# Will this change to a Trainium2 kernel pass its check?

The kernel runs 3 model parts in a row (fnetl, yuan, dsdec) on the 8 cores of one Trainium2 chip. It is written with Tile and Bass and kept as a source tree under src/, which a build step joins into one file. The check builds it, runs it in the instruction-level simulator with the race detector on, and compares the outputs with a reference. The source before the change passes.

## The change

~~~diff
--- a/src/common/exchange.py
+++ b/src/common/exchange.py
@@ -12,6 +12,8 @@
     return Part(src, dst, dict(repeat="R p f -> S p R f"))
 def scatter(src, dst):
     return Part(src, dst, dict(rearrange="R p S f -> S p R f"))
+def scatter_tokens(src, dst):
+    return Part(src, dst, dict(rearrange="R (S b) c -> S (b R) c"))
 def scatter_rows(src, dst):
     return Part(src, dst, dict(rearrange="R (S h) c -> S R h c"))
 def to_root(src, dst, slot):
--- a/src/common/plan.py
+++ b/src/common/plan.py
@@ -31,7 +31,6 @@
     "COS2": ("K", 2400, (128, 320), bf),
     "SIN2": ("K", 3040, (128, 320), bf),
     "M3": ("K", 3680, (128, 128), bf),
-    "M3S": ("K", 3936, (128, 64), bf),
     "STAT": ("K", 4064, (128, 64), f32),
     "LNR": ("K", 4320, (128, 160), f32),
     "GCR": ("K", 4960, (3, 512), bf),
@@ -125,8 +124,9 @@
     "HID3": ("W9", 1344, (128, 6, 24), bf),
     "Y2R0": ("W11", 0, (128, 1024), bf),
     "Y2R1": ("W11", 2048, (128, 1024), bf),
-    "QS": ("W13", 0, (128, 8, 36), bf),
-    "GQ": ("W13", 576, (128, 8, 36), bf),
+    "QS": ("OUT", 0, (24, 1224), bf),
+    "GQ": ("OUT", 2464, (24, 1224), bf),
+    "KT": ("W13", 0, (128, 3), bf),
     "GC": ("OUT", 6144, (24, 2, 512), bf),
     "GCT": ("W13", 1152, (128, 2, 4, 24), bf),
     "QB": ("W13", 1920, (128, 4, 24), bf),
--- a/src/dsdec/config.py
+++ b/src/dsdec/config.py
@@ -7,7 +7,8 @@
 HID = 5472 // 8
 FT = [(128 * m, min(128, HID - 128 * m)) for m in range(6)]
 SCALE = 0.072168784
-ROW = 36
+HEAD_ROW = LATENT + TURNED
+ROW = 2 * HEAD_ROW + DOWN
 ALL = ("core_a", "core_b", "hbm")
 SPEC = {
     "dsdec_w_q": (None, ALL),
--- a/src/dsdec/new_token.py
+++ b/src/dsdec/new_token.py
@@ -1,21 +1,34 @@
 from concourse import mybir
 from src.common.layout import cols
-from src.dsdec.config import DOWN, KC, LATENT, MINE
+from src.dsdec.config import B, DOWN, HEAD_ROW, KC, LATENT, MINE
 ACTF, ALU, BF = mybir.ActivationFunctionType, mybir.AluOpType, mybir.dt.bfloat16
-def latent_row(kit, rows_bank):
+FIRST = 7 * DOWN
+def latent_row(kit, first_bank, rest_bank):
     nc, a, pe, act, dve = kit.nc, kit.arena, kit.pe, kit.act, kit.dve
-    rows = a.bank(rows_bank, 576, rows=MINE, dtype=BF)
+    down = a["GQ"][:, 2 * HEAD_ROW :]
+    first, rest = a.bank(first_bank, FIRST, rows=MINE), a.bank(rest_bank, DOWN, rows=MINE)
     for r in range(8):
-        ins = nc.tensor.transpose(rows[:, DOWN * r : DOWN * r + DOWN], a["GQ"][:DOWN, r, 30:33], a["CB"][:DOWN, :DOWN])
+        out = first[:, DOWN * r : DOWN * r + DOWN] if r < 7 else rest
+        ins = nc.tensor.matmul(out, a["CB"][:B, r:B:8], down, start=True, stop=True)
     pe.hold(nc.scalar, pe.tick(ins))
-    total, log, rate = (a["STAT"][:MINE, 48 + j : 49 + j] for j in range(3))
-    act.tick(nc.scalar.activation(a["DR"][:MINE, :LATENT], rows[:, :LATENT], ACTF.Square, accum_out=total))
-    act.chain()
-    act.tick(nc.scalar.activation(log, total, ACTF.Ln, bias=a["EPS"][:MINE], scale=1.0 / LATENT))
+    total, log, rate = a["STAT"][:MINE, 48:50], a["STAT"][:MINE, 50:51], a["STAT"][:MINE, 51:52]
+    pieces = ((slice(0, FIRST), first), (slice(FIRST, LATENT), rest[:, : LATENT - FIRST]))
+    for j, (at, piece) in enumerate(pieces):
+        act.tick(nc.scalar.activation(a["DR"][:MINE, at], piece, ACTF.Square, accum_out=total[:, j : j + 1]))
+    act.hold(nc.vector)
+    dve.hold(nc.scalar, dve.tick(nc.vector.tensor_reduce(rate, total, mybir.AxisListType.X, ALU.add)))
+    act.tick(nc.scalar.activation(log, rate, ACTF.Ln, bias=a["EPS"][:MINE], scale=1.0 / LATENT))
     act.chain()
     act.hold(nc.vector, act.tick(nc.scalar.activation(rate, log, ACTF.Exp, scale=-0.5)))
-    lat = a["LNB"][:MINE, :]
-    return dve.tick(nc.vector.scalar_tensor_tensor(lat, rows[:, :LATENT], rate, a["GCR"][:, :], ALU.mult, ALU.mult))
+    for at, piece in pieces:
+        ins = nc.vector.scalar_tensor_tensor(a["LNB"][:MINE, at], piece, rate, a["GCR"][:, at], ALU.mult, ALU.mult)
+    return dve.tick(ins)
+def key_column(kit, bank):
+    nc, a, pe, dve = kit.nc, kit.arena, kit.pe, kit.dve
+    out = a.bank(bank, B, rows=64, dtype=BF)
+    key = a["GQ"][:, 2 * HEAD_ROW + DOWN - 64 :]
+    pe.hold(nc.vector, pe.tick(nc.tensor.transpose(out, key, a["CB"][:B, :B])))
+    return dve.tick(nc.vector.tensor_copy(a["KT"][:64, :], out[:, 7:B:8]))
 def turned(kit, made, turned_bank, key_bank):
     nc, a, pe, dve = kit.nc, kit.arena, kit.pe, kit.dve
     dve.hold(nc.tensor, made)
@@ -23,7 +36,7 @@
     for k in range(KC):
         nc.tensor.transpose(out[:, 4 * k : 4 * k + 3], a["LNB"][:MINE, cols(k)], a["CB"][:MINE, :MINE])
     key = a.bank(key_bank, MINE, rows=64)
-    ins = nc.tensor.matmul(key, a["M3S"][:DOWN, :], a["GQ"][:DOWN, 7, 30:33], start=True, stop=True)
+    ins = nc.tensor.matmul(key, a["M3"][:64, 0:64], a["KT"][:64, :], start=True, stop=True)
     pe.hold(nc.vector, pe.tick(ins))
     nc.vector.tensor_copy(a["LNT"][:, 0:KC, :], out.rearrange("p (k b) -> p k b", b=4)[:, :, 0:3])
     return dve.tick(nc.vector.tensor_copy(a["LNT"][:64, KC, :], key))
--- a/src/dsdec/stage_attend.py
+++ b/src/dsdec/stage_attend.py
@@ -1,9 +1,26 @@
 from concourse import mybir
 from src.common.constants import BLOCKS
 from src.dsdec import new_token
-from src.dsdec.config import KC, MINE, TILES
+from src.dsdec.config import B, HEAD_ROW, KC, MINE, TILES
 ACTF, ALU, AX, BF = mybir.ActivationFunctionType, mybir.AluOpType, mybir.AxisListType, mybir.dt.bfloat16
 ROWS = 96
+def place_queries(kit, banks):
+    nc, a, pe, act, dve = kit.nc, kit.arena, kit.pe, kit.act, kit.dve
+    out = []
+    for head in range(2):
+        turned = a.bank(banks[head], (KC + 1) * B, dtype=BF).rearrange("p (k t) -> p k t", t=B)
+        for k in range(KC + 1):
+            rows = 128 if k < KC else 64
+            first = HEAD_ROW * head + 128 * k
+            ins = nc.tensor.transpose(turned[:rows, k, :], a["GQ"][:, first : first + rows], a["CB"][:B, :B])
+        line, engine = (act, nc.scalar) if head else (dve, nc.vector)
+        copy = nc.scalar.copy if head else nc.vector.tensor_copy
+        pe.hold(engine, pe.tick(ins))
+        place = a["QP"][:, :, :, 0:16].rearrange("p k b (r h) -> p k b r h", h=2)[:, :, :, :, head]
+        copy(place[:, 0:KC], turned[:, 0:KC, :].rearrange("p k (b r) -> p k b r", b=MINE))
+        last = copy(place[:64, KC], turned[:64, KC, :].rearrange("p (b r) -> p b r", b=MINE))
+        out.append((line, line.tick(last)))
+    return out
 def scores(kit, half):
     nc, a = kit.nc, kit.arena
     cols = slice(512 * half, 512 * half + 512)
@@ -77,14 +94,14 @@
     nc, a, pe, act, dve = kit.nc, kit.arena, kit.pe, kit.act, kit.dve
     with kit.section("dsdec_attend") as s:
         kit.warm(s, 4, 1)
-        got = a["GQ"][:, :, 0:30].rearrange("p r (k h) -> p k r h", h=2)
-        queries = a["QP"][:, :, :, 0:16].rearrange("p k b (r h) -> p (k b) r h", h=2)
-        placed = dve.tick(nc.vector.tensor_copy(queries, got))
-        row = new_token.latent_row(kit, 5)
-        kit.stream.feed(until="WU3", after=(pe, pe.n))
-        dve.hold(nc.tensor, placed)
+        placed = place_queries(kit, (0, 1))
+        new_token.latent_row(kit, 5, 6)
+        made = new_token.key_column(kit, 7)
+        kit.stream.feed(until="WD3", after=(pe, pe.n))
+        for line, count in placed:
+            line.hold(nc.tensor, count)
         counts = [scores(kit, 0)]
-        turned = new_token.turned(kit, row, 7, 3)
+        turned = new_token.turned(kit, made, 7, 3)
         counts.append(scores(kit, 1))
         dve.hold(nc.tensor, turned)
         counts.append(new_score(kit))
@@ -94,8 +111,8 @@
         act.tick(nc.scalar.mul(a["CTX"][:ROWS, :], a.bank(6, 512, rows=ROWS), rate))
         s.ends(act, a["CTX"])
         s.last()
-        s.ends(pe, *a.get("QP", "LATT", "ROTT", "GQ", "CB", "LNB", "M3S", "LNT", "PR", "PD", "PRT", "LAT"))
-        s.ends(act, *a.get("DR", "STAT", "EPS", "PR", "PRT"))
-        s.ends(dve, *a.get("GQ", "QP", "LNB", "GCR", "LNT", "STAT", "PR", "PD", "PRT", "CB"))
+        s.ends(pe, *a.get("QP", "LATT", "ROTT", "GQ", "CB", "LNB", "M3", "KT", "LNT", "PR", "PD", "PRT", "LAT"))
+        s.ends(act, *a.get("QP", "DR", "STAT", "EPS", "PR", "PRT"))
+        s.ends(dve, *a.get("QP", "KT", "LNB", "GCR", "LNT", "STAT", "PR", "PD", "PRT", "CB"))
         s.ends_all(pe, act, dve)
 
--- a/src/dsdec/stage_cache.py
+++ b/src/dsdec/stage_cache.py
@@ -1,7 +1,6 @@
 from concourse import mybir
 from src.common.constants import IDENT, TURN_D
 from src.common.layout import cols
-from src.common.stream import Load
 from src.dsdec.config import KC, TILES
 ALU, BF = mybir.AluOpType, mybir.dt.bfloat16
 def turn_tiles(kit, banks, jobs):
@@ -22,24 +21,18 @@
 def prepare_weights(kit):
     nc, a, pe, act, dve = kit.nc, kit.arena, kit.pe, kit.act, kit.dve
     with kit.section("dsdec_prepare") as s:
-        nc.vector.memset(a["M3S"][:], 0.0)
         nc.vector.memset(a["QP"][:], 0.0)
-        dve.tick(nc.vector.memset(a["QS"][:], 0.0))
-        s.ends(dve, a["QS"])
         turn = nc.vector.tensor_scalar_mul(a["M3"][:64, 64:128], a["CB"][:64, TURN_D : TURN_D + 64], a["TURN3"][:64, 1:2])
         dve.tick(turn)
         dve.chain()
         m3, cos = a["M3"][:64, 0:64], a["TURN3"][:64, 0:1]
-        rotation = nc.vector.scalar_tensor_tensor(m3, a["CB"][:64, IDENT : IDENT + 64], cos, a["M3"][:64, 64:128], ALU.mult, ALU.add)
-        dve.hold(nc.scalar, dve.tick(rotation))
-        kit.stream.aside(nc.scalar, [Load("M3S", a["M3S"], a["M3S"][8:72, :], m3)])
-        s.at(kit.stream.side, kit.stream.side_count, (a["M3"],))
+        dve.tick(nc.vector.scalar_tensor_tensor(m3, a["CB"][:64, IDENT : IDENT + 64], cos, a["M3"][:64, 64:128], ALU.mult, ALU.add))
         jobs = [(a["WUKT"][:, h, :], [a["WUK"][:, k, 128 * h : 128 * h + 128] for k in range(KC)], 128) for h in range(2)]
         turn_tiles(kit, (0, 1, 2, 3), jobs + sequence_jobs(kit, 0))
         s.last()
         s.ends(pe, *a.get("WUK", "LAT", "ROT", "CB"))
         s.ends(act, *a.get("WUKT", "LATT", "ROTT"))
-        s.ends(dve, *a.get("WUKT", "LATT", "ROTT", "QP", "M3", "M3S", "TURN3"))
+        s.ends(dve, *a.get("WUKT", "LATT", "ROTT", "QP", "M3", "TURN3"))
         s.ends_all(pe, act, dve)
 def sequence_jobs(kit, b):
     a, jobs = kit.arena, []
--- a/src/dsdec/stage_enter.py
+++ b/src/dsdec/stage_enter.py
@@ -14,7 +14,7 @@
             x = a["X3T"][:, half * part : half * part + half, :]
             line.tick(copy(x, total.rearrange("p (m t) -> p m t", m=half)))
             s.ends(line, a["X3T"])
-        kit.stream.feed(16.5, after=(pe, pe.n))
+        kit.stream.feed(32.5, after=(pe, pe.n))
         s.last()
         s.ends(pe, a["CB"])
         s.ends_all(pe, act, dve)
--- a/src/dsdec/stage_ffn.py
+++ b/src/dsdec/stage_ffn.py
@@ -9,7 +9,6 @@
         ident, total = a["CB"][:, :128], a.bank(0, KD * B)
         nc.tensor.matmul(total, ident, a["X3T"][:], start=True, stop=False)
         kit.warm(s, 5, 4)
-        kit.stream.feed(until="WD3", after=(pe, pe.n))
         dve.tick(zero_tail(nc.vector, a["HID3"]))
         for r in range(8):
             ins = nc.tensor.matmul(total, ident, a["GO"][:, r, :], start=False, stop=r == 7)
@@ -42,7 +41,6 @@
             made = dve.tick(nc.vector.tensor_tensor(a["HID3"][:rows, m, :], a["SG3"][:rows, m, :], factor, MULT))
         s.ends(pe, a["H3T"])
         dve.hold(nc.tensor, made)
-        kit.stream.hold(nc.tensor, "WD3")
         for part in range(2):
             out = a.bank(3 + part, KD // 2 * B).rearrange("p (m t) -> p m t", m=KD // 2)
             for m in range(KD // 2):
--- a/src/dsdec/stage_queries.py
+++ b/src/dsdec/stage_queries.py
@@ -1,13 +1,7 @@
 from concourse import mybir
 from src.dsdec import small_norm
-from src.dsdec.config import B, DOWN, KC, KD, SCALE
+from src.dsdec.config import B, DOWN, HEAD_ROW, KD, LATENT, SCALE
 ACTF = mybir.ActivationFunctionType
-def contract(kit, out, weights, first, count, moving):
-    for k in range(KD):
-        ins = kit.nc.tensor.matmul(out, weights[:, k, first : first + count], moving[:, k, :], start=k == 0, stop=k == KD - 1)
-    return ins
-def by_owner(block, b=3):
-    return block.rearrange("p k (s b) -> p k s b", b=b)
 def run(kit):
     nc, a, pe, act, dve = kit.nc, kit.arena, kit.pe, kit.act, kit.dve
     with kit.section("dsdec_queries") as s:
@@ -16,31 +10,33 @@
         dve.hold(nc.tensor, small_norm.run(kit, x3, "dsdec_g_a", a.bank(7, B), squared=squared))
         heads = a.bank(0, 4 * B).rearrange("p (j t) -> p j t", j=4)
         for j, (first, count) in enumerate(((0, 128), (192, 128), (128, 64), (320, 64))):
-            ins = contract(kit, heads[:count, j, :], a["WQ3"], first, count, h)
+            for k in range(KD):
+                w = a["WQ3"][:, k, first : first + count]
+                ins = nc.tensor.matmul(heads[:count, j, :], w, h[:, k, :], start=k == 0, stop=k == KD - 1)
         pe.hold(nc.scalar, pe.tick(ins))
         nc.scalar.copy(a["QB"][:, 0:2, :], heads[:, 0:2, :])
         raw = act.tick(nc.scalar.copy(a["QB"][:64, 2:4, :], heads[:64, 2:4, :]))
-        down = a.bank(1, B, rows=DOWN)
-        pe.hold(nc.vector, pe.tick(contract(kit, down, a["WKV"], 0, DOWN, h)))
-        dve.tick(nc.vector.tensor_copy(a["QS"][:DOWN, :, 30:33], down.rearrange("p (s b) -> p s b", b=3)))
+        down = a.bank(1, DOWN, rows=B)
+        for k in range(KD):
+            ins = nc.tensor.matmul(down, h[:, k, :], a["WKV"][:, k, :], start=k == 0, stop=k == KD - 1)
+        pe.hold(nc.vector, pe.tick(ins))
+        row = a["QS"]
+        dve.tick(nc.vector.tensor_copy(row[:, 2 * HEAD_ROW :], down))
         act.hold(nc.tensor, raw)
         for head in range(2):
-            latent = a.bank(2 + head, KC * B).rearrange("p (k t) -> p k t", k=KC)
-            for k in range(KC):
-                ins = nc.tensor.matmul(latent[:, k, :], a["WUKT"][:, head, 128 * k : 128 * k + 128], a["QB"][:, head, :], start=True, stop=True)
+            latent = a.bank(2 + head, LATENT, rows=B)
+            ins = nc.tensor.matmul(latent, a["QB"][:, head, :], a["WUKT"][:, head, :], start=True, stop=True)
             line, engine = (dve, nc.vector) if head else (act, nc.scalar)
             scaled = nc.vector.tensor_scalar_mul if head else nc.scalar.mul
             pe.hold(engine, pe.tick(ins))
-            out = a["QS"][:, :, 0:24].rearrange("p s (k b h) -> p k s b h", k=KC, h=2)[:, :, :, :, head]
-            line.tick(scaled(out, by_owner(latent), SCALE))
-        turned = a.bank(4, 2 * B, rows=64).rearrange("p (h t) -> p h t", h=2)
+            line.tick(scaled(row[:, HEAD_ROW * head : HEAD_ROW * head + LATENT], latent, SCALE))
+        turned = a.bank(4, 128, rows=B).rearrange("p (h e) -> p h e", h=2)
         for head in range(2):
-            ins = nc.tensor.matmul(turned[:, head, :], a["M3"][:64, 0:64], a["QB"][:64, 2 + head, :], start=True, stop=True)
+            ins = nc.tensor.matmul(turned[:, head, :], a["QB"][:64, 2 + head, :], a["M3"][:64, 0:64], start=True, stop=True)
         pe.hold(nc.scalar, pe.tick(ins))
-        out = a["QS"][:64, :, 24:30].rearrange("p s (b h) -> p h s b", h=2)
-        act.tick(nc.scalar.mul(out, by_owner(turned), SCALE))
-        s.ends(act, a["QS"])
-        s.ends(dve, a["QS"])
+        act.tick(nc.scalar.mul(row[:, : 2 * HEAD_ROW].rearrange("p (h c) -> p h c", h=2)[:, :, LATENT:], turned, SCALE))
+        s.ends(act, row)
+        s.ends(dve, row)
         s.last()
         s.ends(pe, *a.get("SQ3", "ONES_B", "H3T", "WQ3", "WKV", "WUKT", "QB", "M3"))
         s.ends(act, *a.get("X3T", "SQ3", "LNR", "EPS", "QB"))
--- a/src/schedule.py
+++ b/src/schedule.py
@@ -1,5 +1,5 @@
 from concourse import mybir
-from src.common.exchange import gather, scatter, scatter_rows, to_root
+from src.common.exchange import gather, scatter, scatter_rows, scatter_tokens, to_root
 from src.common.kit import Kit
 from src.dsdec import config as dsdec_config
 from src.dsdec import loads as dsdec_loads
@@ -59,7 +59,7 @@
     stage_cache.turn_sequence(kit, 2)
     stage_enter.run(kit)
     stage_queries.run(kit)
-    send(scatter(a["QS"][:], a["GQ"][:]))
+    send(scatter_tokens(a["QS"][:], a["GQ"][:]))
     stage_finish.run(kit)
     stage_attend.run(kit)
     send(*(scatter_rows(a["CTX"][32 * b : 32 * b + 16, :], a["GC"][8 * b : 8 * b + 8]) for b in range(3)))
~~~

## Review

The diff moves QS and GQ from W13 to OUT, adds KT at the start of W13 and drops M3S in src/common/plan.py. Which tiles share the bytes of OUT there, and how large are the regions OUT and W13?

~~~text
$ cat -n src/common/plan.py | sed -n '1,80p'
1	from concourse import mybir
2	bf, f32 = mybir.dt.bfloat16, mybir.dt.float32
3	REGIONS = {
4	    "K": 7552,
5	    "A": 44032,
6	    "B": 32768,
7	    "C": 24576,
8	    "D": 16384,
9	    "F": 27648,
10	    "H": 12288,
11	    "OUT": 10240,
12	    "IN": 10240,
13	    "W1": 2560,
14	    "W2": 6144,
15	    "W6": 4864,
16	    "W7": 1280,
17	    "W8": 1280,
18	    "W9": 1664,
19	    "W11": 4096,
20	    "W12": 768,
21	    "W13": 2304,
22	}
23	PLACES = {
24	    "CB": ("K", 0, (128, 640), bf),
25	    "ONES_B": ("K", 1280, (128, 128), bf),
26	    "IDF": ("K", 1536, (128, 128), f32),
27	    "VECB": ("K", 2048, (128, 108), bf),
28	    "YGA": ("K", 2272, (128, 16), f32),
29	    "EPS": ("K", 2336, (128, 1), f32),
30	    "TURN3": ("K", 2368, (128, 2), bf),
31	    "COS2": ("K", 2400, (128, 320), bf),
32	    "SIN2": ("K", 3040, (128, 320), bf),
33	    "M3": ("K", 3680, (128, 128), bf),
34	    "M3S": ("K", 3936, (128, 64), bf),
35	    "STAT": ("K", 4064, (128, 64), f32),
36	    "LNR": ("K", 4320, (128, 160), f32),
37	    "GCR": ("K", 4960, (3, 512), bf),
38	    "QP": ("K", 5984, (128, 5, 3, 32), bf),
39	    "MASK": ("K", 7488, (128, 1), f32),
40	    "ZERO": ("K", 6976, (128, 256), bf),
41	    "X": ("A", 0, (128, 5, 1024), bf),
42	    "CD": ("A", 10240, (128, 8, 1024), bf),
43	    "SD": ("A", 26624, (128, 8, 1024), bf),
44	    "CT": ("C", 0, (128, 2, 640), bf),
45	    "X1R": ("C", 0, (128, 8, 80), f32),
46	    "CTT": ("C", 2560, (128, 5, 160), bf),
47	    "PT": ("C", 4160, (128, 8, 2, 80), bf),
48	    "XO": ("C", 6720, (128, 1024), bf),
49	    "TABF": ("C", 8768, (128, 512), f32),
50	    "VECR": ("C", 10816, (128, 128), bf),
51	    "CSN": ("C", 11584, (128, 2, 3, 128), bf),
52	    "Y0R": ("C", 13120, (128, 1024), bf),
53	    "H1": ("C", 15360, (128, 4, 640), bf),
54	    "WU1": ("D", 0, (128, 8, 512), bf),
55	    "WD1": ("D", 8192, (128, 4, 1024), bf),
56	    "FOLD": ("H", 0, (128, 4, 256), bf),
57	    "VS": ("W1", 0, (128, 8, 80), f32),
58	    "CV": ("W2", 0, (128, 8, 80), f32),
59	    "SQ": ("W2", 2560, (128, 8, 80), bf),
60	    "X1B0": ("W2", 3840, (128, 4, 80), bf),
61	    "X1B1": ("W2", 4480, (128, 4, 80), bf),
62	    "VB": ("W7", 0, (128, 8, 80), bf),
63	    "Y0T": ("W8", 0, (128, 8, 80), bf),
64	    "Y0G": ("F", 0, (80, 8, 1024), bf),
65	    "OUT0": ("OUT", 0, (128, 8, 320), bf),
66	    "OUT1": ("OUT", 5120, (128, 8, 320), bf),
67	    "IN0": ("IN", 0, (128, 8, 320), bf),
68	    "IN1": ("IN", 5120, (128, 8, 320), bf),
69	    "WG": ("A", 0, (128, 16, 688), bf),
70	    "WU": ("A", 22016, (128, 16, 688), bf),
71	    "WQ": ("B", 0, (128, 16, 256), bf),
72	    "WK": ("B", 8192, (128, 16, 256), bf),
73	    "WV": ("B", 16384, (128, 16, 256), bf),
74	    "WO": ("B", 24576, (128, 2, 2048), bf),
75	    "WDN": ("C", 0, (128, 6, 2048), bf),
76	    "ZN": ("W12", 0, (128, 8, 40), bf),
77	    "GZ": ("IN", 0, (128, 8, 320), bf),
78	    "GZC": ("IN", 5120, (128, 8, 320), bf),
79	    "PTT": ("D", 0, (128, 2, 3, 320), bf),
80	    "V": ("D", 3840, (128, 3, 256), bf),
~~~

OUT holds 10240 bytes and W13 holds 2304; OUT0 fills OUT from 0 to 5120, where QS and GQ now go, and OUT1 lies from 5120. The rest of the table is open. Which later tiles share OUT, W13 and the bytes of DR?

~~~text
$ cat -n src/common/plan.py | sed -n '81,160p'
81	    "P": ("D", 5376, (128, 2, 3, 320), bf),
82	    "QK": ("D", 9216, (128, 4, 320), bf),
83	    "AB": ("D", 11776, (128, 2, 2, 320), bf),
84	    "MIX": ("D", 14336, (128, 2, 320), bf),
85	    "X2": ("W1", 0, (128, 16, 40), f32),
86	    "HT": ("W2", 0, (128, 16, 40), f32),
87	    "SQ2": ("W2", 2560, (128, 16, 40), bf),
88	    "H2T0": ("W2", 3840, (128, 8, 40), bf),
89	    "H2T1": ("W2", 4480, (128, 8, 40), bf),
90	    "HID": ("W6", 0, (128, 6, 320), bf),
91	    "SG": ("W9", 0, (128, 2, 320), bf),
92	    "Y1T": ("W8", 0, (128, 16, 40), bf),
93	    "Y1R": ("W11", 0, (128, 2048), bf),
94	    "XM": ("W11", 0, (128, 16, 24), bf),
95	    "P24": ("W7", 0, (128, 2, 8, 24), bf),
96	    "WG3": ("A", 0, (128, 16, 684), bf),
97	    "WU3": ("A", 21888, (128, 16, 684), bf),
98	    "LATT": ("B", 0, (128, 4, 3, 1024), bf),
99	    "ROTT": ("B", 24576, (128, 3, 1024), bf),
100	    "WQ3": ("D", 0, (128, 16, 384), bf),
101	    "WKV": ("D", 12288, (128, 16, 72), bf),
102	    "LAT": ("F", 0, (128, 3, 8, 512), bf),
103	    "ROT": ("F", 24576, (128, 3, 8, 64), bf),
104	    "WUK": ("H", 0, (128, 4, 256), bf),
105	    "WUV": ("H", 2048, (128, 4, 256), bf),
106	    "WUKT": ("B", 30720, (128, 2, 512), bf),
107	    "WO3": ("H", 4096, (128, 2, 2048), bf),
108	    "GX0": ("W2", 0, (128, 8, 192), bf),
109	    "GX1": ("W2", 3072, (128, 8, 192), bf),
110	    "X3T": ("W12", 0, (128, 16, 24), bf),
111	    "GO": ("OUT", 0, (128, 8, 384), bf),
112	    "X4": ("W1", 0, (128, 16, 24), f32),
113	    "HT3": ("W2", 0, (128, 16, 24), f32),
114	    "DR": ("W2", 0, (128, 576), f32),
115	    "SQ3": ("W2", 2560, (128, 16, 24), bf),
116	    "H3T": ("W2", 3840, (128, 16, 24), bf),
117	    "PR": ("W6", 0, (128, 1040), bf),
118	    "PRT": ("W6", 2080, (128, 9, 96), bf),
119	    "CTX": ("W6", 3808, (128, 512), bf),
120	    "OS": ("W7", 0, (128, 16, 24), bf),
121	    "Y2T": ("W8", 0, (128, 16, 24), bf),
122	    "SG3": ("W9", 0, (128, 6, 24), f32),
123	    "FS0": ("W9", 576, (128, 8, 24), bf),
124	    "FS1": ("W9", 960, (128, 8, 24), bf),
125	    "HID3": ("W9", 1344, (128, 6, 24), bf),
126	    "Y2R0": ("W11", 0, (128, 1024), bf),
127	    "Y2R1": ("W11", 2048, (128, 1024), bf),
128	    "QS": ("W13", 0, (128, 8, 36), bf),
129	    "GQ": ("W13", 576, (128, 8, 36), bf),
130	    "GC": ("OUT", 6144, (24, 2, 512), bf),
131	    "GCT": ("W13", 1152, (128, 2, 4, 24), bf),
132	    "QB": ("W13", 1920, (128, 4, 24), bf),
133	    "MX3": ("W13", 2112, (128, 2, 24), bf),
134	    "LNT": ("W13", 2208, (128, 5, 3), bf),
135	    "PD": ("W13", 2240, (128, 3), bf),
136	    "LNB": ("D", 14592, (128, 512), bf),
137	}
~~~

The diff rewrites latent_row in src/dsdec/new_token.py with waits on act, dve and pe lines. What do its present lines wait on, and where is the chain between the activations?

~~~text
$ cat -n src/dsdec/new_token.py | sed -n '1,40p'
1	from concourse import mybir
2	from src.common.layout import cols
3	from src.dsdec.config import DOWN, KC, LATENT, MINE
4	ACTF, ALU, BF = mybir.ActivationFunctionType, mybir.AluOpType, mybir.dt.bfloat16
5	def latent_row(kit, rows_bank):
6	    nc, a, pe, act, dve = kit.nc, kit.arena, kit.pe, kit.act, kit.dve
7	    rows = a.bank(rows_bank, 576, rows=MINE, dtype=BF)
8	    for r in range(8):
9	        ins = nc.tensor.transpose(rows[:, DOWN * r : DOWN * r + DOWN], a["GQ"][:DOWN, r, 30:33], a["CB"][:DOWN, :DOWN])
10	    pe.hold(nc.scalar, pe.tick(ins))
11	    total, log, rate = (a["STAT"][:MINE, 48 + j : 49 + j] for j in range(3))
12	    act.tick(nc.scalar.activation(a["DR"][:MINE, :LATENT], rows[:, :LATENT], ACTF.Square, accum_out=total))
13	    act.chain()
14	    act.tick(nc.scalar.activation(log, total, ACTF.Ln, bias=a["EPS"][:MINE], scale=1.0 / LATENT))
15	    act.chain()
16	    act.hold(nc.vector, act.tick(nc.scalar.activation(rate, log, ACTF.Exp, scale=-0.5)))
17	    lat = a["LNB"][:MINE, :]
18	    return dve.tick(nc.vector.scalar_tensor_tensor(lat, rows[:, :LATENT], rate, a["GCR"][:, :], ALU.mult, ALU.mult))
19	def turned(kit, made, turned_bank, key_bank):
20	    nc, a, pe, dve = kit.nc, kit.arena, kit.pe, kit.dve
21	    dve.hold(nc.tensor, made)
22	    out = a.bank(turned_bank, 4 * KC, dtype=BF)
23	    for k in range(KC):
24	        nc.tensor.transpose(out[:, 4 * k : 4 * k + 3], a["LNB"][:MINE, cols(k)], a["CB"][:MINE, :MINE])
25	    key = a.bank(key_bank, MINE, rows=64)
26	    ins = nc.tensor.matmul(key, a["M3S"][:DOWN, :], a["GQ"][:DOWN, 7, 30:33], start=True, stop=True)
27	    pe.hold(nc.vector, pe.tick(ins))
28	    nc.vector.tensor_copy(a["LNT"][:, 0:KC, :], out.rearrange("p (k b) -> p k b", b=4)[:, :, 0:3])
29	    return dve.tick(nc.vector.tensor_copy(a["LNT"][:64, KC, :], key))
~~~

The table shows GO at OUT 0 of 6144 bytes, GC from OUT 6144 and DR at W2 0, and the diff puts KT at W13 0; W2 also holds GX0 and H3T. Lines 10 to 29 tie PE, Act and DVE by hold, tick and chain; their meaning was not shown. The diff uses act.hold(nc.vector) without a count. What do hold and tick do?

~~~text
$ cat -n src/common/lines.py | sed -n '1,60p'
1	class Line:
2	    def __init__(self, tc, engine, name):
3	        self.engine = engine
4	        self.sem = tc.alloc_semaphore(f"line_{name}")
5	        self.n = 0
6	    def tick(self, instruction):
7	        instruction.then_inc(self.sem, 1)
8	        self.n += 1
9	        return self.n
10	    def hold(self, engine, count=None):
11	        engine.wait_ge(self.sem, self.n if count is None else count)
12	    def chain(self):
13	        self.engine.wait_ge(self.sem, self.n)
~~~

lines.py 6 to 13 shows tick raises one semaphore and its count, and hold and chain wait for at least the count, the newest where none is given. The diff drops stream.hold of WD3 and moves the feeds. Where in src are WD3, TURNED, stream.feed, stream.hold and aside set or called?

~~~text
$ grep -rnE 'WD3|TURNED|stream\.(feed|hold|aside|side)|Load\(|def (feed|hold|aside|section|ends|at|last|bank|warm|ends_all)\b|import Stream|class ' src
src/common/section.py:1:class Section:
src/common/section.py:13:    def ends(self, line, *tensors):
src/common/section.py:15:    def ends_all(self, *lines):
src/common/section.py:18:    def at(self, sem, value, tensors):
src/common/section.py:20:    def last(self):
src/common/kit.py:5:from src.common.stream import Stream
src/common/kit.py:6:class Kit:
src/common/kit.py:18:    def section(self, name):
src/common/kit.py:20:    def warm(self, s, bank, microseconds):
src/common/arena.py:5:class Arena:
src/common/arena.py:30:    def bank(self, i, cols, *, rows=128, at=0, dtype=mybir.dt.float32):
src/common/lines.py:1:class Line:
src/common/lines.py:10:    def hold(self, engine, count=None):
src/common/stream.py:7:class Stream:
src/common/stream.py:21:    def feed(self, size=None, *, until=None, after=None):
src/common/stream.py:30:    def aside(self, engine, loads):
src/common/stream.py:47:    def hold(self, engine, *keys):
src/common/constants.py:31:    return Load("MASK", kit.arena["MASK"], kit.arena["MASK"][:], table[bass.ds(row, 128), :])
src/common/constants.py:38:    kit.stream.start(Load("IDF", a["IDF"], a["IDF"][:], table[:, 0:128]))
src/common/constants.py:39:    loads = [Load("TABF", a["TABF"], a["TABF"][:], table[:, 128:640])]
src/common/constants.py:41:        loads.append(Load("VECR", rows, rows[at : at + blocks, :], ins[name][:].rearrange("(r w) -> r w", w=128)))
src/common/constants.py:42:    kit.stream.aside(engine, loads + extra)
src/common/constants.py:44:    nc, dve, a, hold = kit.nc, kit.dve, kit.arena, kit.stream.hold
src/common/constants.py:53:    kit.stream.hold(nc.vector, "TABF")
src/common/constants.py:55:    kit.stream.hold(nc.tensor, "VECR")
src/common/layout.py:8:    return [Load(place, a, a[:, i : i + step, :], whole[:, i : i + step, :]) for i in range(0, blocks, step)]
src/common/exchange.py:6:class Part(NamedTuple):
src/common/exchange.py:19:class Exchange:
src/build.py:43:class Module:
src/build.py:112:            self.edit(n.lineno, line.index(n.name.encode(), line.index(b"class " if isinstance(n, ast.ClassDef) else b"def ", n.col_offset) + 4), n.name, self.prefix + n.name)
src/fnetl/stage_rows.py:13:        constants.start_tables(kit, nc.scalar, [Load("XO", a["XO"], a["XO"][:ROWS, :], own), mask])
src/fnetl/stage_rows.py:14:        kit.stream.feed(until="WD1")
src/fnetl/stage_ffn.py:83:        kit.stream.feed(until="WO", after=(pe, 3))
src/fnetl/dft.py:7:    nc, a, pe, act, dve, hold = kit.nc, kit.arena, kit.pe, kit.act, kit.dve, kit.stream.hold
src/fnetl/loads.py:6:    out = [Load(f"CT{c}", a["CT"], a["CT"][:80, c, :], ins[name][:, :]) for c, name in enumerate(("fnetl_cos_t", "fnetl_sin_t"))]
src/fnetl/loads.py:10:        out.append(Load(f"X{i}", a["X"], a["X"][:, i : i + n, :], rows))
src/fnetl/loads.py:14:            out.append(Load(f"{place}{k}", a[place], a[place][:, k : k + 2, :], rows[:, k : k + 2, :]))
src/fnetl/stage_norm.py:15:        kit.stream.feed(16, after=(pe, full[1]))
src/dsdec/stage_enter.py:17:        kit.stream.feed(16.5, after=(pe, pe.n))
src/dsdec/config.py:1:B, D, HEADS, LATENT, TURNED, PAST = 24, 2048, 16, 512, 64, 1024
(72 lines in all)
~~~

TURNED is 64 and LATENT 512 at src/dsdec/config.py line 1, so HEAD_ROW resolves to 576. The listing broke off before WD3. Open: unloaded WD3 read without its hold. What does Stream.feed take from its queue, which semaphores does hold wait for, and does aside share them?

~~~text
$ cat -n src/common/stream.py | sed -n '1,60p'
1	from collections import namedtuple
2	RING = 12
3	Load = namedtuple("Load", "key target dst src")
4	Ticket = namedtuple("Ticket", "section sem value")
5	def kilobytes(load):
6	    return load.dst.free_nbytes() / 1024
7	class Stream:
8	    def __init__(self, tc):
9	        self.nc = tc.nc
10	        self.sems = [tc.alloc_semaphore(f"stream_{i}") for i in range(RING)]
11	        self.counts = [0] * RING
12	        self.turn = 0
13	        self.section = None
14	        self.pending, self.tickets = [], {}
15	        self.side, self.side_count = tc.alloc_semaphore("stream_side"), 0
16	    def enter(self, section):
17	        self.section, self.counts, self.side_count = section, [0] * RING, 0
18	    def plan(self, *lists):
19	        for loads in lists:
20	            self.pending += loads
21	    def feed(self, size=None, *, until=None, after=None):
22	        if after:
23	            after[0].hold(self.nc.sync, after[1])
24	        if until:
25	            size = sum(map(kilobytes, self.pending[: 1 + max(i for i, x in enumerate(self.pending) if x.key == until)]))
26	        while self.pending and size >= kilobytes(self.pending[0]) - 0.01:
27	            load = self.pending.pop(0)
28	            size -= kilobytes(load)
29	            self.start(load)
30	    def aside(self, engine, loads):
31	        for load in loads:
32	            engine.dma_start(load.dst, load.src).then_inc(self.side, 16)
33	        self.side_count += 16 * len(loads)
34	        for load in loads:
35	            self.section.at(self.side, self.side_count, (load.target,))
36	            self.tickets[load.key] = [Ticket(self.section, self.side, self.side_count)]
37	    def start(self, load):
38	        engine = self.nc.sync
39	        i = self.turn % RING
40	        self.turn += 1
41	        if self.counts[i]:
42	            engine.wait_ge(self.sems[i], self.counts[i])
43	        engine.dma_start(load.dst, load.src).then_inc(self.sems[i], 16)
44	        self.counts[i] += 16
45	        self.section.at(self.sems[i], self.counts[i], (load.target,))
46	        self.tickets.setdefault(load.key, []).append(Ticket(self.section, self.sems[i], self.counts[i]))
47	    def hold(self, engine, *keys):
48	        for ticket in (t for key in keys for t in self.tickets[key]):
49	            if ticket.section is self.section:
50	                engine.wait_ge(ticket.sem, ticket.value)
~~~

For the hold on WD3 that the diff drops from src/dsdec/stage_ffn.py, which feeds and holds and banks stand in src/dsdec?

~~~text
$ grep -rnE 'W[DUG]3|Load|load|stream\.(feed|hold|aside)|\.bank\(|kit\.warm|kit\.section' src/dsdec
src/dsdec/stage_enter.py:4:    with kit.section("dsdec_enter") as s:
src/dsdec/stage_enter.py:7:            total = a.bank(part, 192)
src/dsdec/stage_enter.py:17:        kit.stream.feed(16.5, after=(pe, pe.n))
src/dsdec/stage_out.py:6:    with kit.section("dsdec_out") as s:
src/dsdec/stage_out.py:7:        turned = a.bank(2, 2 * KC * B, dtype=mybir.dt.bfloat16).rearrange("p (h k t) -> p h k t", h=2, k=KC)
src/dsdec/stage_out.py:13:        mixed = a.bank(0, 2 * B).rearrange("p (h t) -> p h t", h=2)
src/dsdec/stage_out.py:21:        out = a.bank(1, KD * B).rearrange("p (m t) -> p m t", m=KD)
src/dsdec/stage_cache.py:4:from src.common.stream import Load
src/dsdec/stage_cache.py:15:        out = a.bank(banks[n % len(banks)], width, rows=rows, dtype=BF)
src/dsdec/stage_cache.py:24:    with kit.section("dsdec_prepare") as s:
src/dsdec/stage_cache.py:35:        kit.stream.aside(nc.scalar, [Load("M3S", a["M3S"], a["M3S"][8:72, :], m3)])
src/dsdec/stage_cache.py:52:    with kit.section(f"dsdec_turn{b}") as s:
src/dsdec/stage_ffn.py:8:    with kit.section("dsdec_ffn") as s:
src/dsdec/stage_ffn.py:9:        ident, total = a["CB"][:, :128], a.bank(0, KD * B)
src/dsdec/stage_ffn.py:11:        kit.warm(s, 5, 4)
src/dsdec/stage_ffn.py:12:        kit.stream.feed(until="WD3", after=(pe, pe.n))
src/dsdec/stage_ffn.py:22:        dve.hold(nc.tensor, small_norm.run(kit, a["X4"][:], "dsdec_g_m", a.bank(7, B), squared=squared))
src/dsdec/stage_ffn.py:23:        nc.scalar.preload_act_table(ACTF.Silu)
src/dsdec/stage_ffn.py:25:        gate, up = (a.bank(bank, len(FT) * B).rearrange("p (m t) -> p m t", m=len(FT)) for bank in (1, 2))
src/dsdec/stage_ffn.py:28:            outs = (gate[:count, m, :], "WG3"), (up[up_from : up_from + count, m, :], "WU3")
src/dsdec/stage_ffn.py:45:        kit.stream.hold(nc.tensor, "WD3")
src/dsdec/stage_ffn.py:47:            out = a.bank(3 + part, KD // 2 * B).rearrange("p (m t) -> p m t", m=KD // 2)
src/dsdec/stage_ffn.py:58:        s.ends(pe, *a.get("X3T", "GO", "CB", "SQ3", "ONES_B", "WG3", "WU3", "HID3", "WDN"))
src/dsdec/stage_finish.py:6:    with kit.section("dsdec_finish") as s:
src/dsdec/stage_finish.py:7:        kit.warm(s, 4, 3)
src/dsdec/stage_finish.py:9:            total, m = a.bank(part, 192), slice(KD // 2 * part, KD // 2 * part + KD // 2)
src/dsdec/stage_finish.py:15:            rows, out = a.bank(2 + part, 1024, rows=B, dtype=BF), a[f"Y2R{part}"][:B, :]
src/dsdec/stage_attend.py:13:            out = a.bank(half, 512)[32 * b : 32 * b + 32, :]
src/dsdec/stage_attend.py:21:            out = a.bank(2, 1)[32 * b : 32 * b + 32, :]
src/dsdec/stage_attend.py:29:    banks = [a.bank(0, 512, rows=ROWS), a.bank(1, 512, rows=ROWS), a.bank(2, 1, rows=ROWS)]
src/dsdec/stage_attend.py:52:        turned = a.bank(3 + half, 4 * ROWS, dtype=BF)
src/dsdec/stage_attend.py:61:    last = a.bank(5, ROWS, rows=MINE, dtype=BF)
src/dsdec/stage_attend.py:69:            out = a.bank(6, 512)[32 * b : 32 * b + 32, :]
src/dsdec/stage_attend.py:78:    with kit.section("dsdec_attend") as s:
src/dsdec/stage_attend.py:79:        kit.warm(s, 4, 1)
src/dsdec/stage_attend.py:84:        kit.stream.feed(until="WU3", after=(pe, pe.n))
src/dsdec/stage_attend.py:94:        act.tick(nc.scalar.mul(a["CTX"][:ROWS, :], a.bank(6, 512, rows=ROWS), rate))
src/dsdec/loads.py:2:from src.common.stream import Load
src/dsdec/loads.py:8:        out += [Load("LAT", a["LAT"], a["LAT"][:, b, t : t + 4], whole[:, t : t + 4]) for t in (0, 4)]
src/dsdec/loads.py:10:    return out + [Load("ROT", a["ROT"], a["ROT"][:], rot)]
(57 lines in all)
~~~

stream.py line 49 makes hold wait only for loads of the same section; feed at line 23 waits on sync, and aside uses a separate semaphore. The listing for stage_ffn.py names banks 0 to 5 and 7. New hazards: banks 0, 1, 5, 6, 7 and STAT columns 48 to 51 reused within dsdec_attend. In stage_attend.py, which lines write those?

~~~text
$ cat -n src/dsdec/stage_attend.py | sed -n '7,76p'
7	def scores(kit, half):
8	    nc, a = kit.nc, kit.arena
9	    cols = slice(512 * half, 512 * half + 512)
10	    for k in range(KC + 1):
11	        for b in range(MINE):
12	            q, keys = (a["QP"][:, k, b, :], a["LATT"][:, k, b, cols]) if k < KC else (a["QP"][:64, k, b, :], a["ROTT"][:64, b, cols])
13	            out = a.bank(half, 512)[32 * b : 32 * b + 32, :]
14	            ins = nc.tensor.matmul(out, q, keys, start=k == 0, stop=k == KC)
15	    return kit.pe.tick(ins)
16	def new_score(kit):
17	    nc, a, pe = kit.nc, kit.arena, kit.pe
18	    for b in range(MINE):
19	        for k in range(KC + 1):
20	            rows = 128 if k < KC else 64
21	            out = a.bank(2, 1)[32 * b : 32 * b + 32, :]
22	            ins = nc.tensor.matmul(out, a["QP"][:rows, k, b, :], a["LNT"][:rows, k, b : b + 1], start=k == 0, stop=k == KC)
23	    return pe.tick(ins)
24	def softmax(kit, counts):
25	    nc, a, pe, act, dve = kit.nc, kit.arena, kit.pe, kit.act, kit.dve
26	    stat = a["STAT"]
27	    top, total = stat[:ROWS, 16:19], stat[:ROWS, 24:27]
28	    low, whole, rate = (stat[:ROWS, 32 + j : 33 + j] for j in range(3))
29	    banks = [a.bank(0, 512, rows=ROWS), a.bank(1, 512, rows=ROWS), a.bank(2, 1, rows=ROWS)]
30	    for i, bank in enumerate(banks):
31	        pe.hold(nc.vector, counts[i])
32	        dve.tick(nc.vector.tensor_reduce(top[:, i : i + 1], bank, AX.X, ALU.max))
33	    dve.chain()
34	    dve.hold(nc.scalar, dve.tick(nc.vector.tensor_reduce(low, top, AX.X, ALU.max, negate=True)))
35	    done = []
36	    for i, bank in enumerate(banks):
37	        cols = slice(512 * i, 512 * i + 512) if i < 2 else slice(1024, 1025)
38	        ins = nc.scalar.activation(a["PR"][:ROWS, cols], bank, ACTF.Exp, bias=low, accum_out=total[:, i : i + 1])
39	        done.append(act.tick(ins))
40	    act.hold(nc.vector, done[2])
41	    dve.tick(nc.vector.tensor_reduce(whole, total, AX.X, ALU.add))
42	    dve.chain()
43	    dve.tick(nc.vector.reciprocal(rate, whole))
44	    fresh = dve.tick(nc.vector.tensor_scalar_mul(a["PD"][:ROWS, :], a["CB"][:ROWS, BLOCKS : BLOCKS + 3], a["PR"][:ROWS, 1024:1025]))
45	    return done, fresh, rate
46	def context(kit, done, fresh):
47	    nc, a, pe, act, dve = kit.nc, kit.arena, kit.pe, kit.act, kit.dve
48	    ident, prt = a["CB"], a["PRT"]
49	    moved = []
50	    for half in range(2):
51	        act.hold(nc.tensor, done[half])
52	        turned = a.bank(3 + half, 4 * ROWS, dtype=BF)
53	        for t in range(4):
54	            at = 128 * (4 * half + t)
55	            ins = nc.tensor.transpose(turned[:, ROWS * t : ROWS * t + ROWS], a["PR"][:ROWS, at : at + 128], ident[:ROWS, :ROWS])
56	        line, engine = (act, nc.scalar) if half else (dve, nc.vector)
57	        copy = nc.scalar.copy if half else nc.vector.tensor_copy
58	        pe.hold(engine, pe.tick(ins))
59	        moved.append((line, line.tick(copy(prt[:, 4 * half : 4 * half + 4, :].rearrange("p t r -> p (t r)"), turned))))
60	    dve.hold(nc.tensor, fresh)
61	    last = a.bank(5, ROWS, rows=MINE, dtype=BF)
62	    pe.hold(nc.vector, pe.tick(nc.tensor.transpose(last, a["PD"][:ROWS, :], ident[:ROWS, :ROWS])))
63	    moved.append((dve, dve.tick(nc.vector.tensor_copy(prt[:MINE, TILES, :], last))))
64	    for t in range(TILES + 1):
65	        if t % 4 == 0:
66	            line, count = moved[t // 4]
67	            line.hold(nc.tensor, count)
68	        for b in range(MINE):
69	            out = a.bank(6, 512)[32 * b : 32 * b + 32, :]
70	            if t < TILES:
71	                p, lat = prt[:, t, 32 * b : 32 * b + 32], a["LAT"][:, b, t, :]
72	            else:
73	                p, lat = prt[:MINE, t, 32 * b : 32 * b + 32], a["LNB"][:MINE, :]
74	            ins = nc.tensor.matmul(out, p, lat, start=t == 0, stop=t == TILES)
75	    return pe.tick(ins)
76	def run(kit):
~~~

WD3 is now started in dsdec_attend but read in dsdec_ffn, and place_queries writes banks 0 and 1 that stage_finish.py lines 9 to 15 also name. How does section.py order one section after another, and are in-flight loads and banks included?

~~~text
$ cat -n src/common/section.py | sed -n '1,60p'
1	class Section:
2	    def __init__(self, kit, name):
3	        self.kit, self.done = kit, {}
4	        self.guard = kit.tc.tile_critical(name=name, done=self.done)
5	    def __enter__(self):
6	        for line in self.kit.lines:
7	            line.n = 0
8	        self.kit.arena.touched.clear()
9	        self.kit.arena.used.clear()
10	        self.kit.stream.enter(self)
11	        self.guard.__enter__()
12	        return self
13	    def ends(self, line, *tensors):
14	        self.at(line.sem, line.n, tensors)
15	    def ends_all(self, *lines):
16	        for line in lines:
17	            self.ends(line, *(self.kit.arena.banks[i] for i in sorted(self.kit.arena.touched)))
18	    def at(self, sem, value, tensors):
19	        self.done.setdefault((sem, value), []).extend(t[:] for t in tensors)
20	    def last(self):
21	        for line in self.kit.lines:
22	            if line.n:
23	                line.chain()
24	                line.tick(line.engine.nop())
25	                self.at(line.sem, line.n, ())
26	    def __exit__(self, *exc):
27	        listed = {t.name for tensors in self.done.values() for t in tensors}
28	        missing = {name for name in self.kit.arena.used if self.kit.arena.placed[name].name not in listed}
29	        assert exc[0] or not missing, f"done= leaves out {sorted(missing)}: the section would drain"
30	        for line in self.kit.lines:
31	            assert exc[0] or not line.n or (line.sem, line.n) in self.done, "last() is missing"
32	        return self.guard.__exit__(*exc)
~~~

STAT columns in softmax run from 16 to 34, clear of 48 to 51; banks 0, 1, 5, 6 and 7 recur only after the held counts placed or made. section.py gives used banks and loads to tile_critical as done. Open: GQ in OUT takes remote writes. What does exchange.py wait for before a peer writes there?

~~~text
$ cat -n src/common/exchange.py | sed -n '1,75p'
1	from typing import NamedTuple
2	from concourse import mybir
3	from concourse.libnrt import PhysicalAddress, get_dma_mask_from_physical, logical_to_physical_core_id
4	CORES = [list(range(8))]
5	ARMS = 128
6	class Part(NamedTuple):
7	    src: object
8	    dst: object
9	    form: dict
10	    slot: object = None
11	def gather(src, dst):
12	    return Part(src, dst, dict(repeat="R p f -> S p R f"))
13	def scatter(src, dst):
14	    return Part(src, dst, dict(rearrange="R p S f -> S p R f"))
15	def scatter_rows(src, dst):
16	    return Part(src, dst, dict(rearrange="R (S h) c -> S R h c"))
17	def to_root(src, dst, slot):
18	    return Part(src, dst, {}, slot)
19	class Exchange:
20	    def __init__(self, tc):
21	        self.tc = tc
22	    def send(self, *parts):
23	        outs = [part.dst for part in parts]
24	        with self.tc.collective(replica_groups=CORES, shared_outs=outs, sems=len(outs)) as cc:
25	            waits = []
26	            for part, arrived in zip(parts, cc.sems):
27	                if part.slot:
28	                    self._to_root(cc, arrived, part)
29	                else:
30	                    waits.append((part, arrived, cc.remote_dma_broadcast_einops(part.dst, part.src, remote_sem=arrived, **part.form)))
31	            for part, arrived, step in waits:
32	                cc.wait_inc(arrived, step, acquire=[part.dst])
33	        self.tc.no_sync_barrier()
34	    def _to_root(self, cc, arrived, part):
35	        for arm in self.tc.SwitchCoreId([mybir.EngineType.Pool], n=ARMS):
36	            rank, root = place_of(arm)
37	            engines = get_dma_mask_from_physical(int(arm), root.phys)
38	            cc.remote_dma(part.slot(rank), part.src, remote_sem=arrived, pid=root.pnc, routing_id=root.rid, dma_engine_mask=engines)
39	            if rank == 0:
40	                cc.wait_inc(arrived, sum(masks_to_root(arm)), acquire=[part.dst])
41	    def on_root(self, engines):
42	        for arm in self.tc.SwitchCoreId(engines, n=ARMS):
43	            if place_of(arm)[0] == 0:
44	                yield arm
45	def place_of(arm):
46	    rank = arm.logical % 8
47	    return rank, PhysicalAddress.from_phys(logical_to_physical_core_id(arm.logical - rank, arm.node_id_4))
48	def masks_to_root(arm):
49	    cores = [logical_to_physical_core_id(arm.logical + r, arm.node_id_4) for r in range(8)]
50	    return [get_dma_mask_from_physical(core, int(arm)).bit_count() for core in cores]
~~~

exchange.py lines 24 to 33 shows a collective per send with the destination in shared_outs, an arrival wait that acquires it, and no handshake in this file. The new form of scatter_tokens puts core R inside the partition group of GQ. Which lines of lib/concourse handle remote_dma_broadcast_einops, its rearrange form and shared_outs?

~~~text
$ grep -rnE 'def remote_dma_broadcast_einops|remote_dma_broadcast_einops\(|def collective\(|shared_outs|def no_sync_barrier|def _?(parse|plan|lower|resolve)_?[a-z_]*(einops|broadcast|rearrange)' lib/concourse
(library or docs, not printed)
~~~

The listing pointed to lib/concourse/tile.py lines 952 to 989, where the destination is checked against shared_outs and the trigger goes to gpsimd, and to lib/concourse/bass.py line 811. Open: peers writing GQ in reused OUT bytes, and the form of scatter_tokens. Which guard against early remote writes and which limits on the form stand there?

~~~text
$ cat -n lib/concourse/tile.py | sed -n '952,1030p'
(library or docs, not printed)
~~~

By tile.py lines 972 to 974, this call carries the entry-barrier wait if it is the first operation of its collective in a basic block. Line 996 only hands the rearrange form on, so the form stays open, as does the handover across sections for WD3. With these weighed as open, does the changed kernel pass the check?

## Verdict

1. The change sends queries as 24 token rows, moves QS and GQ into OUT, transposes the queries in dsdec_attend, drops M3S and loads WD3 earlier.
2. Memory: QS ends at 24 x 0 + 2 x 1224 = 2448, GQ at 2464 + 2448 = 4912, below GC at 6144 (plan.py 105 to 136).
3. Weightiest risk: the count of latent_row is dropped and turned reads LNB after waiting for made. The old count was the LNB write. The new one is key_column's later tick on the same DVE line; lines.py 6 to 11 counts upward and waits for at least that number, so LNB, KT and bank 7 are all covered.
4. Banks: scores reuses 0 and 1 after both placed counts; context reuses 5 and 6 (stage_attend.py 61, 69) after made. STAT 48 to 51 is clear of softmax, 16 to 34 (stage_attend.py 27 to 28).
5. Values: row 8b + R of GQ is picked by CB column R + 8b; the key is columns 8 to 71 of R = 7. Both match.
6. Open: WD3 lost its hold, but stream.py 45 and 49 show holds act within a section and the load is in done; the wait in dsdec_ffn is likely Tile's. Tile's handover of the banks to dsdec_attend and library support for the form were not read; likely sound.
7. Passes.

Forecast: passes.

## The check

~~~text
tile_stack_fnetl_yuan_dsdec.py: 41 modules, 1797 lines
Relative error of output 0 in the simulator: 2.731e-03
Relative error of output 1 in the simulator: 6.265e-03
Relative error of output 2 in the simulator: 7.225e-03
1 passed
~~~

## What the pass rests on

The check printed one pass with relative errors up to 7.225e-03, so the forecast held, though a pass does not show why. Step 3 of the verdict rests on the wait for made at the head of turned. Does taking that wait alone from src/dsdec/new_token.py make the kernel fail, and under which name?

In turned, dve.hold(nc.tensor, made) keeps the PE behind the DVE tick of key_column, which on the same DVE line follows the LNB writes of latent_row. It guards the PE's reads of LNB and KT and its rewriting of bank 7, which key_column's DVE copy reads. Before it the PE waits on the DVE only for the first count of place_queries, so without it these accesses have no order, and the race detector should report a conflict between PE and DVE on LNB, KT or bank 7.

~~~diff
--- a/src/dsdec/new_token.py
+++ b/src/dsdec/new_token.py
@@ -31,7 +31,6 @@
     return dve.tick(nc.vector.tensor_copy(a["KT"][:64, :], out[:, 7:B:8]))
 def turned(kit, made, turned_bank, key_bank):
     nc, a, pe, dve = kit.nc, kit.arena, kit.pe, kit.dve
-    dve.hold(nc.tensor, made)
     out = a.bank(turned_bank, 4 * KC, dtype=BF)
     for k in range(KC):
         nc.tensor.transpose(out[:, 4 * k : 4 * k + 3], a["LNB"][:MINE, cols(k)], a["CB"][:MINE, :MINE])
~~~

The build should succeed and the run should end in a data race, likely named RaceCondition, between the PE and the DVE on LNB, KT or bank 7 in dsdec_attend; the exact tile depends on timing.

~~~text
tile_stack_fnetl_yuan_dsdec.py: 41 modules, 1796 lines
E   concourse.bass_interp.WorkerRaceCondition: Worker process crashed during simulation: 1 (exit code 1), 2 (exit code 1), 3 (exit code 1), 4 (exit code 1), 5 (exit code 1), 6 (exit code 1), 7 (exit code 1), 8 (exit code 1)
E   Worker 6 raised bass_rust.RaceCondition: Single-core race (core 5)
E   READ(timed_kernel/LNB_2901) without proper synchronization with prior op WRITE(timed_kernel/LNB_2901) which is DVE instruction #150, but this READ is only synchronized with DVE instructions through #148.
E   Prior Instruction I-2902 : DVE TensorScalarPtr wait:S[stream_1]>=96 out=[dt.bfloat16@timed_kernel/LNB_2901_set:[[512, 3], [1, 504]]] in=[dt.float32@bank5_set:[[512, 3], [1, 504]], dt.float32@timed_kernel/STAT_500_set+51:[[64, 3], [1, 1]], dt.bfloat16@timed_kernel/GCR_115_set:[[512, 3], [1, 504]]] op0=AluOpType.mult reverse0=False op1=AluOpType.mult reverse1=False apply_transpose=False is_tensor_scalar_addr=False is_scalar_tensor_tensor=True is_tensor_tensor_scan=False negate_second_output=False  layer=timed_kernel
E   Current Instruction I-2932 :  PE Matmult out=[dt.bfloat16@bank7_set:[[1024, 128], [1, 3]]] in=[dt.bfloat16@timed_kernel/CB_167_set:[[640, 3], [1, 3]], dt.bfloat16@timed_kernel/LNB_2901_set:[[512, 3], [1, 128]]] start_tensor_calc=True stop_tensor_calc=True is_transpose=True tile_size=(32, 128) tile_position=(0, 0)  layer=timed_kernel
E   Prior WRITE AP: PhysicalAccessPattern(ap=[[512, 3], [1, 504]], offset=0, dtype=dt.bfloat16, dynamic_ap_info=None, memref='timed_kernel/LNB_2901', memsetref='timed_kernel/LNB_2901_set', shape_register=None, bass_ap=None)
E   Current READ AP: PhysicalAccessPattern(ap=[[512, 3], [1, 128]], offset=0, dtype=dt.bfloat16, dynamic_ap_info=None, memref='timed_kernel/LNB_2901', memsetref='timed_kernel/LNB_2901_set', shape_register=None, bass_ap=None)
E   Shadow view of prior WRITE:1731
E   Shadow view of current READ:1739
E   Prior Instruction Traceback:
E     File "test_sim_stack_fnetl_yuan_dsdec.py", line 1161, in test_tile_stack_fnetl_yuan_dsdec
E       _rtest()
E     File "test_sim_stack_fnetl_yuan_dsdec.py", line 867, in test_tile_stack_fnetl_yuan_dsdec
E       _ret = tile_stack_fnetl_yuan_dsdec_kernel(tc, ins, outs)
E     File "src/main.py:5, in tile_stack_fnetl_yuan_dsdec_kernel
E       schedule__run(tc, ins, outs)
E     File "src/schedule.py:26, in schedule__run
E       schedule__dsdec(kit)
E     File "src/schedule.py:64, in schedule__dsdec
E       dsdec_stage_attend__run(kit)
E     File "src/dsdec/stage_attend.py:98, in dsdec_stage_attend__run
E       dsdec_new_token__latent_row(kit, 5, 6)
E     File "src/dsdec/new_token.py:24, in dsdec_new_token__latent_row
E       ins = nc.vector.scalar_tensor_tensor(a["LNB"][:dsdec_config__MINE, at], piece, rate, a["GCR"][:, at], dsdec_new_token__ALU.mult, dsdec_new_token__ALU.mult)
E   Current Instruction Traceback:
E     File "test_sim_stack_fnetl_yuan_dsdec.py", line 1161, in test_tile_stack_fnetl_yuan_dsdec
E       _rtest()
E     File "test_sim_stack_fnetl_yuan_dsdec.py", line 867, in test_tile_stack_fnetl_yuan_dsdec
E       _ret = tile_stack_fnetl_yuan_dsdec_kernel(tc, ins, outs)
E     File "src/main.py:5, in tile_stack_fnetl_yuan_dsdec_kernel
E       schedule__run(tc, ins, outs)
E     File "src/schedule.py:26, in schedule__run
E       schedule__dsdec(kit)
E     File "src/schedule.py:64, in schedule__dsdec
E       dsdec_stage_attend__run(kit)
E     File "src/dsdec/stage_attend.py:104, in dsdec_stage_attend__run
E       turned = dsdec_new_token__turned(kit, made, 7, 3)
E     File "src/dsdec/new_token.py:36, in dsdec_new_token__turned
E       nc.tensor.transpose(out[:, 4 * k : 4 * k + 3], a["LNB"][:dsdec_config__MINE, common_layout__cols(k)], a["CB"][:dsdec_config__MINE, :dsdec_config__MINE])
E   caused by RuntimeError: in instruction I-2932: OpDebugInfo(OpDebugInfoData { op_name: None, tensorizer_id: None, filename: Some("tile_stack_fnetl_yuan_dsdec.py"), lineno: Some(518), bass_funcname: Some("dsdec_new_token__turned"), kernel_name: Some("test_tile_stack_fnetl_yuan_dsdec:timed_kernel"), 
E   (The other workers' errors are in this exception's `raised`, and on stderr.)
1 failed
~~~

## Why

In src/dsdec/stage_attend.py the change drops the count returned by latent_row; turned in src/dsdec/new_token.py waits instead for made, the tick of key_column. That tick comes later on the same DVE line, whose count rises by one per tick, and hold waits for at least the given value, so the PE's transposes follow the LNB writes. The changed kernel passed; with dve.hold(nc.tensor, made) removed, worker 6 raised RaceCondition: the PE's read of LNB was synchronized with DVE instructions through #148, while the write was #150. The runs do not isolate KT, bank 7, the move of QS and GQ into OUT, or the dropped WD3 hold. In these runs the PE's read of LNB held behind a DVE count no earlier than that of the LNB write, and failed once that wait was gone.

Read before the verdict: src/common/plan.py:1-80, src/common/plan.py:81-160, src/dsdec/new_token.py:1-40, src/common/lines.py:1-60, src/common/stream.py:1-60, src/dsdec/stage_attend.py:7-76, src/common/section.py:1-60, src/common/exchange.py:1-75, lib/concourse/tile.py:952-1030.
